# Will this change to a Trainium2 kernel pass its check?

The kernel runs 3 model parts in a row (qformer, siglip, santa) on the 8 cores of one Trainium2 chip. It is written with Tile and Bass and kept as a source tree under src/, which a build step joins into one file. The check builds it, runs it in the instruction-level simulator with the race detector on, and compares the outputs with a reference. The source before the change passes.

## The change

~~~diff
--- a/src/common/setup.py
+++ b/src/common/setup.py
@@ -20,15 +20,20 @@
         for view, source in qformer_load.first_vectors(k, k.stack):
             act.dma_start(out=view, in_=source).then_inc(k.setup_sem, 16)
         k.pid = sp.partition_id()
-        first, *others = qformer_load.own_vectors(k, p, k.stack, half)
-        for view, source in others:
-            sp.dma_start(out=view, in_=source).then_inc(k.setup_sem, 16)
+        parts = qformer_load.own_vectors(k, p, k.stack, half)
+        weights = qformer_load.own_weights(k, p)
+        for i, (t, view, source) in enumerate(weights):
+            if i == 2:
+                for v, x in parts:
+                    sp.dma_start(out=v, in_=x).then_inc(k.setup_sem, 16)
+            sp.dma_start(out=view, in_=source).then_inc(k.w_sems[i], 16)
+            s.counted(k.w_sems[i], 16, t)
         s.counted(k.setup_sem, 16 * len(k.stack.parts), k.stack.raw)
         c.fill(k, s)
         heads.zeros(k, s, p)
         s.pool.settle()
         s.pool.did(nc.gpsimd.memset(k.stack3.raw[:], 0.0))
-    return first
+        qformer_load.later_vectors(k, p, k.stack2)
 def more_vectors(k, name, queue, sem, stack, extra=()):
     parts = [*stack.parts, *[x for _, *xs in extra for x in xs]]
     with Section(k, name) as s:
--- a/src/common/vectors.py
+++ b/src/common/vectors.py
@@ -5,13 +5,16 @@
         self.rows, self.used, self.at, self.parts = rows, 0, {}, []
         self.raw = put(name + "_raw", [rows, 128], dtype)
         self.cols = put(name + "_cols", [128, rows], F32)
-    def add(self, name, src, rows, width=128, start=0, same_rows=False):
-        if not same_rows:
-            self.at[name] = (self.used, rows)
-            self.used += rows
-        r0 = self.at[name][0]
+    def add(self, name, src, rows, width=128, start=0, spread=None):
+        if name not in self.at:
+            n = 4 if spread else rows
+            self.at[name] = (self.used, n)
+            self.used += n
+        first, step = spread or (0, 1)
+        r0 = self.at[name][0] + first
         assert self.used <= self.rows, name
-        self.parts.append((self.raw[r0 : r0 + rows, start : start + width], src.rearrange("(r w) -> r w", w=width)))
+        out = self.raw[r0 : r0 + step * (rows - 1) + 1 : step, start : start + width]
+        self.parts.append((out, src.rearrange("(r w) -> r w", w=width)))
     def turn(self, k, s, bank):
         ps = k.arena.bank(bank, BF)[:, 0 : self.rows]
         a = s.pe.did(k.nc.tensor.transpose(ps, self.raw[:], k.consts.ident[0 : self.rows, 0 : self.rows]))
--- a/src/qformer/cross_attention.py
+++ b/src/qformer/cross_attention.py
@@ -3,12 +3,13 @@
 from src.qformer import heads
 from src.qformer.config import SCALE
 from src.qformer.plan import CROSS
+def queries(k, s, p):
+    ps = k.arena.bank(3)[:, 0:256]
+    a = s.pe.did(chain(k.nc, ps, [(p.w_cq[:, j, :], blocks_of(p.x_all[0], 32, j)) for j in range(6)]))
+    heads.queries(k, s, p, ps, a, "q_b_cq", 1)
 def run(k, s, p):
-    ps = k.arena.bank(5)[:, 0:256]
-    a = s.pe.did(chain(k.nc, ps, [(p.w_cq[:, j, :], blocks_of(p.x_all[0], 32, j)) for j in range(6)]))
-    marks = heads.queries(k, s, p, ps, a, "q_b_cq", 1)
     kT = p.kT[:].rearrange("p r c -> p (r c)")
-    units = [(p.qz[:, u, :], kT, marks[u]) for u in range(3)]
+    units = [(p.qz[:, u, :], kT, []) for u in range(3)]
     a = attend(k, s, units, 8, (heads.whole(lambda t: p.v[:, t, :]), []), SCALE, CROSS, k.attn.views(3, 8), heads.finish(k, s, p))
     s.hand(p.mix_give, a)
 
--- a/src/qformer/inputs.py
+++ b/src/qformer/inputs.py
@@ -8,9 +8,8 @@
     for g, (rows, tokens, slots) in enumerate(((96, slice(0, 12), slice(0, 8)), (80, slice(12, 32), slice(0, 4)), (80, slice(12, 32), slice(4, 8)))):
         ps, ins = turn_blocks(k, [p.x_nat[g][:, 128 * j : 128 * j + 128] for j in range(6)], g, rows)
         a = s.pe.did(ins)
-        line, copy = (s.act, nc.scalar.copy) if g == 1 else (s.dve, nc.vector.tensor_copy)
-        line.wait(a)
-        marks.append(line.did(copy(xT[:, :, slots, tokens], ps.rearrange("p j (c i) -> p j c i", c=slots.stop - slots.start))))
+        s.dve.wait(a)
+        marks.append(s.dve.did(nc.vector.tensor_copy(xT[:, :, slots, tokens], ps.rearrange("p j (c i) -> p j c i", c=slots.stop - slots.start))))
     return marks
 def turn_own(k, s, p, bank):
     ps, ins = turn_blocks(k, [p.x_own[:, 128 * j : 128 * j + 128] for j in range(6)], bank, 32)
--- a/src/qformer/layer.py
+++ b/src/qformer/layer.py
@@ -17,39 +17,56 @@
             line.wait(a)
         b = heads.mask_bias(k, s, p, "q_b_q", 0)
         s.act.wait(b)
-        self_attention.run(k, s, p, self_attention.project(k, s, p, marks), lambda s: memory.turn(k, s, p, a))
+        self_attention.run(k, s, p, self_attention.project(k, s, p, marks))
+        warm(k, 4)
     k.x.scatter("mix0", p.mix_got[0][:], p.mix_give[:])
 def first_out(k, p):
     with Section(k, "q_out0") as s:
-        k.norm.meet(s, p.r, p.x_give, p.xb)
+        k.norm.meet(s, p.r, p.x_give, p.xb, p.memT)
         s.pe.meet(p.w_o, 0, 1, 2)
         own = inputs.turn_own(k, s, p, 3)
+        a = memory.turn(k, s, p)
+        s.pe.wait(a)
         keys = lambda b, *tiles: memory.keys(k, s, p, b, tiles)
-        keys(0, 0, 1)
         ps, a = project(k, s, lambda c: p.w_o[:, c, :], lambda c: p.mix_got[0][:, c, :], 8, 6, 0)
         marks = []
         def rest(s):
+            marks.append(keys(0, 2, 3))
             memory.keys_out(k, s, p, 0, marks[-1])
-            memory.keys_out(k, s, p, 1, keys(1, 0, 1, 2, 3))
-        fill = [lambda s: keys(0, 2), lambda s: marks.append(keys(0, 3)), rest]
+            marks.append(keys(1, 0, 1, 2, 3))
+        fill = [lambda s: keys(0, 0), lambda s: keys(0, 1), rest]
         residual.close(k, s, p, ps, (a, own), ("q_g_a", "q_b_a", None), fill)
+        memory.keys_out(k, s, p, 1, marks[-1])
     k.x.gather("x0", p.x_all[0][:], p.x_give[:].rearrange("p j t -> p (j t)"))
     k.x.scatter("k", p.kT[:], p.k_give[:])
-def values(k, p):
-    with Section(k, "q_values") as s:
+def cross_half(k, p):
+    with Section(k, "q_cross_q") as s:
+        s.pe.meet(p.w_cq, *MEMORY)
         a = k.stack2.turn(k, s, 4)
         s.dve.wait(a)
         s.dve.did(k.nc.vector.tensor_tensor(p.xb[:], p.xb[:], k.wide("q_b_co", 32), ALU.add))
         s.pool.wait(a)
-        heads.mask_bias(k, s, p, "q_b_cq", 1)
-        memory.values(k, s, p)
+        a = heads.mask_bias(k, s, p, "q_b_cq", 1)
+        s.act.wait(a)
+        memory.values(k, s, p, 0)
+        cross_attention.queries(k, s, p)
+        memory.values(k, s, p, 1)
     k.x.scatter("v", p.v[:], p.v_give[:])
-def cross_half(k, p):
     with Section(k, "q_cross") as s:
-        k.attn.meet(s, p.mix_give, p.qz)
-        s.pe.meet(p.w_cq, p.kT, *CROSS.banks())
+        k.attn.meet(s, p.mix_give)
+        s.pe.meet(p.kT, *CROSS.banks())
         cross_attention.run(k, s, p)
     k.x.scatter("mix1", p.mix_got[1][:], p.mix_give[:])
+def second_out(k, p):
+    with Section(k, "q_out1") as s:
+        k.norm.meet(s, p.r, p.x_give, p.xb)
+        s.pe.meet(p.w_co, 0, 1, 2)
+        warm(k, 8)
+        ps, a = project(k, s, lambda c: p.w_co[:, c, :], lambda c: p.mix_got[1][:, c, :], 8, 6, 0)
+        fill = [lambda s: warm(k, 2), lambda s: warm(k, 3), lambda s: warm(k, 14)]
+        residual.close(k, s, p, ps, (a,), ("q_g_c", "q_b_c", "q_b_down"), fill)
+        k.nc.scalar.preload_act_table_set("gelu_apprx_tanh_and_others")
+    k.x.gather("x1", p.x_all[1][:], p.x_give[:].rearrange("p j t -> p (j t)"))
 def ffn(k, p, beside):
     with Section(k, "q_ffn") as s:
         beside(s)
@@ -63,16 +80,6 @@
         k.stack3.turn(k, s, 6)
         warm(k, 12)
     k.x.scatter("y", p.y_got[:], p.y_give[:])
-def second_out(k, p):
-    with Section(k, "q_out1") as s:
-        k.norm.meet(s, p.r, p.x_give, p.xb)
-        s.pe.meet(p.w_co, 0, 1, 2)
-        warm(k, 8)
-        ps, a = project(k, s, lambda c: p.w_co[:, c, :], lambda c: p.mix_got[1][:, c, :], 8, 6, 0)
-        fill = [lambda s: warm(k, 2), lambda s: warm(k, 3), lambda s: warm(k, 14)]
-        residual.close(k, s, p, ps, (a,), ("q_g_c", "q_b_c", "q_b_down"), fill)
-        k.nc.scalar.preload_act_table_set("gelu_apprx_tanh_and_others")
-    k.x.gather("x1", p.x_all[1][:], p.x_give[:].rearrange("p j t -> p (j t)"))
 def close(k, s, p):
     k.norm.meet(s, p.r, p.y0T)
     s.pe.meet(*range(5))
--- a/src/qformer/load.py
+++ b/src/qformer/load.py
@@ -8,12 +8,15 @@
         stack.add("q_" + n, k.ins["qformer_" + n][:], 6)
     return list(stack.parts)
 def own_vectors(k, p, stack, half):
-    own = own_columns(k.pid)
-    n = len(stack.parts)
+    own, n = own_columns(k.pid), len(stack.parts)
     for name in ("b_k", "b_q"):
         stack.add("q_" + name, k.ins["qformer_" + name][own], 1)
     stack.add("mask", half[k.pid, :], 1)
-    return [(p.row_v[:], k.ins["qformer_b_v"][own].unsqueeze(0)), *stack.parts[n:]]
+    return stack.parts[n:]
+def own_weights(k, p):
+    own = own_columns(k.pid)
+    parts = [(t, t[:], blocks(k, n)[:, :, own]) for n, t in (("w_k", p.w_k), ("w_q", p.w_q), ("w_v", p.w_v))]
+    return [*parts, (p.row_v, p.row_v[:], k.ins["qformer_b_v"][own].unsqueeze(0))]
 def later_vectors(k, p, stack):
     i = k.ins
     stack.add("q_b_cq", i["qformer_b_cq"][own_columns(k.pid)], 1)
@@ -25,28 +28,23 @@
     st.load(p.rows, (p.rows[:, 0:768], row("b_ck")), (p.rows[:, 768:1536], row("b_cv")))
 def tokens(k, p):
     return [(t[:], k.ins["qformer_x"][lo:hi, :]) for t, (lo, hi) in zip(p.x_nat, ((0, 96), (96, 176), (176, 256)))]
-def first(k, p, st, row_v):
-    x, own = k.ins["qformer_x"], own_columns(k.pid)
-    for n, t in (("w_q", p.w_q), ("w_v", p.w_v)):
-        st.load(t, (t[:], blocks(k, n)[:, :, own]))
-    st.load(p.row_v, row_v)
+def first(k, p, st):
+    x = k.ins["qformer_x"]
+    st.load(p.x_own, (p.x_own[0:12, :], x[bass.ds(k.pid * 12, 12), :]), (p.x_own[12:32, :], x[bass.ds(k.pid * 20 + 96, 20), :]))
     st.load(p.mem_nat, (p.mem_nat[:], k.ins["qformer_mem"][:, :]))
-    st.load(p.x_own, (p.x_own[0:12, :], x[bass.ds(k.pid * 12, 12), :]), (p.x_own[12:32, :], x[bass.ds(k.pid * 20 + 96, 20), :]))
     memory_rows(k, p, st)
     out_weights(k, "w_o", p.w_o, st)
 def out_weights(k, name, t, st):
     src = k.ins["qformer_" + name].rearrange("(j r) c -> r j c", r=192)
     st.load(t, *[(t[:, e::2, :], src[64 * e : 64 * e + 128, :, :]) for e in range(2)])
-def keys(k, p, st):
-    for half, t in enumerate(p.w_ck):
-        st.load(t, (t[:], blocks(k, "w_ck")[:, :, 384 * half : 384 * half + 384]))
-    st.load(p.w_cq, (p.w_cq[:], blocks(k, "w_cq")[:, :, own_columns(k.pid)]))
-def values(k, p, st):
-    for half, t in enumerate(p.w_cv):
-        st.load(t, (t[:], blocks(k, "w_cv")[:, :, 384 * half : 384 * half + 384]))
+def memory(k, p, st):
+    for name, pair in (("w_ck", p.w_ck), ("w_cv", p.w_cv)):
+        for half, t in enumerate(pair):
+            st.load(t, (t[:], blocks(k, name)[:, :, 384 * half : 384 * half + 384]))
+        if name == "w_ck":
+            st.load(p.w_cq, (p.w_cq[:], blocks(k, "w_cq")[:, :, own_columns(k.pid)]))
 def late(k, p, st):
     out_weights(k, "w_co", p.w_co, st)
     st.load(p.w_up, (p.w_up[:], blocks(k, "w_up")))
-def down_weights(k, p, st):
     st.load(p.w_down, (p.w_down[:], blocks(k, "w_down")))
 
--- a/src/qformer/memory.py
+++ b/src/qformer/memory.py
@@ -3,13 +3,13 @@
 from src.qformer.plan import MEMORY
 def starts(c):
     return c // 2 * 192 + c % 2 * 64
-def turn(k, s, p, free):
-    s.pe.wait(free)
-    for bank, (lo, hi) in ((MEMORY[0], (0, 8)), (7, (8, 11))):
+def turn(k, s, p):
+    for bank, (lo, hi) in zip(MEMORY, ((0, 8), (8, 11))):
         ps, ins = turn_blocks(k, [p.mem_nat[:, 128 * j : 128 * j + 128] for j in range(lo, hi)], bank, 128)
         a = s.pe.did(ins)
-        s.act.wait(a)
-        s.act.did(k.nc.scalar.copy(p.memT[:, lo:hi, :], ps))
+        s.dve.wait(a)
+        a = s.dve.did(k.nc.vector.tensor_copy(p.memT[:, lo:hi, :], ps))
+    return a
 def keys(k, s, p, b, tiles):
     nc, ps = k.nc, k.arena.bank(MEMORY[b])
     for t in tiles:
@@ -23,15 +23,13 @@
     ps = k.arena.bank(MEMORY[b])
     a = s.act.did(k.nc.scalar.copy(p.k_give[:, 4 * b : 4 * b + 4, :], ps.rearrange("p (s r) -> p s r", r=128)))
     s.hand(MEMORY[b], a)
-def values(k, s, p):
+def values(k, s, p, b):
     nc = k.nc
-    for b, bank in enumerate(MEMORY):
-        ps = k.arena.bank(bank)[:, 0:384]
-        chain(nc, ps, [(p.memT[:, j, :], p.w_cv[b][:, j, :]) for j in range(11)], stop=False)
-        a = s.pe.did(nc.tensor.matmul(ps, lhsT=k.consts.ones[0:1, :], rhs=p.rows[:, 768 + 384 * b : 1152 + 384 * b], start=False, stop=True))
-        give = p.v_give[:].rearrange("p (j e) c -> p j e c", e=2)
-        line, copy = (s.dve, nc.vector.tensor_copy) if b else (s.act, nc.scalar.copy)
-        line.wait(a)
-        for e in range(2):
-            line.did(copy(give[:, 2 * b : 2 * b + 2, e, :], ps.rearrange("p (j c) -> p j c", c=192)[:, :, 64 * e : 64 * e + 128]))
+    ps = k.arena.bank(MEMORY[b])[:, 0:384]
+    chain(nc, ps, [(p.memT[:, j, :], p.w_cv[b][:, j, :]) for j in range(11)], stop=False)
+    a = s.pe.did(nc.tensor.matmul(ps, lhsT=k.consts.ones[0:1, :], rhs=p.rows[:, 768 + 384 * b : 1152 + 384 * b], start=False, stop=True))
+    give = p.v_give[:].rearrange("p (j e) c -> p j e c", e=2)
+    s.act.wait(a)
+    for e in range(2):
+        s.act.did(nc.scalar.copy(give[:, 2 * b : 2 * b + 2, e, :], ps.rearrange("p (j c) -> p j c", c=192)[:, :, 64 * e : 64 * e + 128]))
 
--- a/src/qformer/self_attention.py
+++ b/src/qformer/self_attention.py
@@ -24,12 +24,12 @@
             act.wait(m)
             made.append(act.did(nc.scalar.copy(p.v_self[:], vps)))
     return keys, units, values, made
-def run(k, s, p, work, last):
+def run(k, s, p, work):
     keys, units, values, made = work
     values(0)
     units = [(p.qz[:, u, :], p.kT_self[:], [keys, *units[u]]) for u in range(3)]
     groups = heads.whole(lambda t: p.v_self[:, t, :])
-    fill = [lambda s: None, lambda s: values(1), lambda s: None, lambda s: None, last]
+    fill = [lambda s: None, lambda s: values(1)]
     a = attend(k, s, units, 2, (groups, made), SCALE, SELF, k.attn.views(3, 2), heads.finish(k, s, p), fill)
     s.hand(p.mix_give, a)
 
--- a/src/santa/plan.py
+++ b/src/santa/plan.py
@@ -1,7 +1,7 @@
 from src.common.arena import BF, F32
 class Plan:
     def __init__(self, m):
-        p = m.santa.put
+        p = m.early.again().put
         self.w_k, self.w_v = p("t_w_k", [128, 16, 128], BF), p("t_w_v", [128, 16, 128], BF)
         self.w_q, self.w_o = p("t_w_q", [128, 16, 256], BF), p("t_w_o", [128, 16, 256], BF)
         p = m.kept.put
--- a/src/schedule.py
+++ b/src/schedule.py
@@ -28,7 +28,7 @@
         self.early = a.region("early", 42752)
         self.outs = a.region("outs", 24576)
         self.siglip = a.region("siglip", 29120)
-        self.santa = a.region("santa", 24576)
+        self.siglip_out = a.region("siglip_out", 20736)
         self.work = a.region("work", 62 * 1024)
         self.last = self.work.again(36 * 1024)
 class State:
@@ -46,6 +46,7 @@
         self.col, self.wide = columns.col, columns.wide
         self.stream, self.warm = Stream(self), Warm(put, BF)
         self.x_sems = [tc.alloc_semaphore(f"x{i}") for i in range(3)]
+        self.w_sems = [tc.alloc_semaphore(f"w{i}") for i in range(4)]
         self.y0_all = self.nc.dram_tensor("y0_all", [256, 768], BF)
         self.y1_all = self.nc.dram_tensor("y1_all", [256, 1152], BF)
         self.w_rest = self.nc.dram_tensor("w_rest", [128, 1152], BF)
@@ -69,42 +70,39 @@
     p, s, t = QformerPlan(m), SiglipPlan(m), SantaPlan(m)
     with tc.manual_schedule():
         k.x = Exchanges(k, NAMES, [*p.shared(), *s.shared(), *t.shared(), k.y0_all, k.y1_all])
-        row_v = setup(k, p)
-        st.load(p.w_k, (p.w_k[:], qformer_load.blocks(k, "w_k")[:, :, qformer_load.own_columns(k.pid)]))
-        qformer_load.first(k, p, st, row_v)
-        qformer_load.keys(k, p, st)
+        setup(k, p)
+        qformer_load.first(k, p, st)
+        qformer_load.memory(k, p, st)
         qformer.self_half(k, p)
-        more_vectors(k, "vectors2", k.nc.sync, k.vector_sems[0], k.stack2, qformer_load.later_vectors(k, p, k.stack2) or ())
-        qformer_load.values(k, p, st)
-        first_rows, last_rows = siglip_load.out_weights(k, s, st)
+        more_vectors(k, "vectors2", k.nc.sync, k.vector_sems[0], k.stack2)
+        siglip_load.out_rest(k, st)
         qformer.first_out(k, p)
-        qformer.values(k, p)
         st.after(p.x_all[0])
         qformer_load.late(k, p, st)
-        siglip_load.vectors(k, k.stack3)
-        more_vectors(k, "vectors3", k.nc.sync, k.vector_sems[1], k.stack3, santa_load.vectors(k, t, k.stack3))
-        siglip_load.out_rest(k, st)
+        siglip_load.loads(k, s, st)
         qformer.cross_half(k, p)
         st.after(p.mix_got[1])
-        qformer_load.down_weights(k, p, st)
-        siglip_load.loads(k, s, st)
+        siglip_load.out_weights(k, s, st, slice(0, 4))
         qformer.second_out(k, p)
         st.after(p.x_all[1])
-        siglip_load.up_weights(k, s, st)
+        extra = [*siglip_load.vectors(k, k.stack3), *santa_load.vectors(k, t, k.stack3)]
+        more_vectors(k, "vectors3", k.nc.sync, k.vector_sems[1], k.stack3, extra)
         qformer.ffn(k, p, lambda sec: pack(k, sec, s))
         st.after(p.y_got)
-        first_rows()
+        siglip_load.out_weights(k, s, st, slice(4, 8))
+        siglip_load.up_weights(k, s, st)
         between(k, p, s)
         st.after(s.x_all[0])
-        last_rows()
         siglip_load.down_weights(k, s, st)
-        santa_load.cache(k, "k_past", t.k_nat, st)
+        for name, tensor in (("k_past", t.k_nat), ("v_past", t.v_nat)):
+            santa_load.cache(k, name, tensor, st)
         siglip.attention(k, s)
+        st.after(s.mix_got)
+        santa_load.loads(k, t, st, ("w_k", "w_v"))
         siglip.out(k, s)
         santa.turn_keys(k, t)
         st.after(s.x_all[1])
-        santa_load.cache(k, "v_past", t.v_nat, st)
-        santa_load.loads(k, t, st, ("w_k", "w_v", "w_q", "w_o"))
+        santa_load.loads(k, t, st, ("w_q", "w_o"))
         siglip.ffn(k, s)
         last(k, s, t)
         store(k, k.outs[0], k.y0_all)
--- a/src/siglip/attention.py
+++ b/src/siglip/attention.py
@@ -12,7 +12,7 @@
     for i, bank in enumerate((4, 5, 6, 3)):
         ps = k.arena.bank(bank)[0:108, 0:256]
         a = pe.did(chain(nc, ps, [(p.w_qkv[:, j, i, :], blocks_of(p.x_all[0], 32, j)) for j in range(9)]))
-        bias = k.col(f"s_pack{i}", parts=108)
+        bias = k.col("s_pack", i, parts=108)
         if i % 2:
             s.act.wait(a)
             marks.append(s.act.did(nc.scalar.activation(p.qk[:, i, :], ps, ACT.Identity, bias=bias)))
--- a/src/siglip/load.py
+++ b/src/siglip/load.py
@@ -13,21 +13,20 @@
     src = k.ins["siglip_w_o"].rearrange("(r h d) c -> h r d c", r=8, h=2)
     out = k.w_rest.rearrange("(h r e) c -> h r e c", h=2, r=8)
     st.load(k.w_rest, *[(out[h], src[h, :, 64:72, :]) for h in range(2)], run=1152)
-def out_weights(k, p, st):
-    src = k.ins["siglip_w_o"].rearrange("(r h d) c -> r h d c", r=8, h=2)
-    block = lambda t, i, r: (t[:, i, :], src[r, :, 0:64, :])
-    return lambda: st.load(p.w_o[0], *[block(p.w_o[0], i, i) for i in range(4)], run=1152), lambda: st.load(
-        p.w_o[1], *[block(p.w_o[1], i, 4 + i) for i in range(4)], (p.w_o[1][:, 4, :], k.w_rest[:, :]), reads=[k.w_rest], run=1152)
+def out_weights(k, p, st, cores):
+    src = k.ins["siglip_w_o"].rearrange("(r h d) c -> h d r c", r=8, h=2)
+    t = p.w_o[cores.start // 4]
+    parts = [(t[64 * h : 64 * h + 64, 0:4, :], src[h, 0:64, cores, :]) for h in range(2)]
+    rest = [(t[:, 4, :], k.w_rest[:, :])] if cores.stop == 8 else []
+    st.load(t, *parts, *rest, reads=[k.w_rest] if rest else ())
 def vectors(k, stack):
     i = k.ins
     for n in ("g_a", "b_a", "b_o", "g_m", "b_m", "b_down"):
         stack.add("s_" + n, i["siglip_" + n][:], 9)
-    for h in range(2):
-        for e, n in enumerate(("b_q", "b_k")):
-            name = f"s_pack{2 * h + e}"
-            at = 36 * (2 * h + e)
-            stack.add(name, i["siglip_" + n][72 * h : 72 * h + 72], 1, 72)
-            stack.add(name, i["siglip_b_v"][at : at + 36], 1, 36, start=72, same_rows=True)
+    stack.add("s_pack", i["siglip_b_q"][:], 2, 72, spread=(0, 2))
+    stack.add("s_pack", i["siglip_b_k"][:], 2, 72, spread=(1, 2))
+    stack.add("s_pack", i["siglip_b_v"][:], 4, 36, start=72, spread=(0, 1))
     stack.add("s_b_up", i["siglip_b_up"][0:512], 4)
     stack.add("s_b_up4", i["siglip_b_up"][512:538], 1, 26)
+    return ()
 
--- a/src/siglip/plan.py
+++ b/src/siglip/plan.py
@@ -7,9 +7,9 @@
         self.w_qkv = p("s_w_qkv", [128, 9, 4, 108], BF)
         self.w_up = p("s_w_up", [128, 9, 538], BF)
         self.w_down = p("s_w_down", [128, 5, 1152], BF)
-        p = m.santa.again().put
+        p = m.early.again(24576).put
         self.w_raw = [p(f"s_raw_{n}", [128, 9, 144], BF) for n in ("q", "k", "v")]
-        p = m.early.again().put
+        p = m.siglip_out.put
         self.w_o = [p("s_w_o0", [128, 4, 1152], BF), p("s_w_o1", [128, 5, 1152], BF)]
         p = m.kept.put
         self.y1T = p("s_y1T", [128, 9, 32], BF)
~~~

## Review

The change moves weights, tiles and waits across many files of src/, and src/schedule.py holds the order of sections and the regions. How do the regions, semaphores and stages of src/schedule.py stand before the change?

~~~text
$ cat -n src/schedule.py | sed -n '1,80p'
1	from src.common.arena import BF, F32, Arena
2	from src.common.attend import Scratch
3	from src.common.consts import Consts
4	from src.common.exchange import Exchanges
5	from src.common.lines import Section
6	from src.common.norm import Norm
7	from src.common.rows_out import natural, store
8	from src.common.setup import more_vectors, setup
9	from src.common.stream import Stream
10	from src.common.warm import Warm
11	from src.common.vectors import Columns, Stack
12	from src.qformer import layer as qformer
13	from src.qformer import load as qformer_load
14	from src.qformer.plan import Plan as QformerPlan
15	from src.santa import layer as santa
16	from src.santa import load as santa_load
17	from src.santa import residual as santa_residual
18	from src.santa.plan import Plan as SantaPlan
19	from src.siglip import layer as siglip
20	from src.siglip import load as siglip_load
21	from src.siglip import residual as siglip_residual
22	from src.siglip.pack import pack
23	from src.siglip.plan import Plan as SiglipPlan
24	NAMES = ("k", "v", "mix0", "x0", "mix1", "x1", "y", "y0", "s_x0", "s_mix", "s_x1", "s_y", "y1", "t_res", "t_h", "t_q", "t_mix", "t_y")
25	class Memory:
26	    def __init__(self, a):
27	        self.kept = a.region("kept", 25 * 1024)
28	        self.early = a.region("early", 42752)
29	        self.outs = a.region("outs", 24576)
30	        self.siglip = a.region("siglip", 29120)
31	        self.santa = a.region("santa", 24576)
32	        self.work = a.region("work", 62 * 1024)
33	        self.last = self.work.again(36 * 1024)
34	class State:
35	    def __init__(self, tc, ins, outs):
36	        self.tc, self.nc, self.ins, self.outs = tc, tc.nc, ins, outs
37	        self.arena = Arena(self.nc)
38	        self.memory = m = Memory(self.arena)
39	        put = m.kept.put
40	        self.sems = {n: tc.alloc_semaphore("line_" + n) for n in ("pe", "act", "dve", "pool")}
41	        self.eye_sem, self.setup_sem, self.v_row_sem = (tc.alloc_semaphore(n) for n in ("eye", "setup", "v_row"))
42	        self.vector_sems = [tc.alloc_semaphore(f"vectors{i}") for i in range(2)]
43	        self.consts, self.norm, self.attn = Consts(self, put), Norm(put), Scratch(put)
44	        self.stack, self.stack2, self.stack3 = Stack(put, "stack", 21), Stack(put, "stack2", 40), Stack(put, "stack3", 100)
45	        columns = Columns(self.stack, self.stack2, self.stack3)
46	        self.col, self.wide = columns.col, columns.wide
47	        self.stream, self.warm = Stream(self), Warm(put, BF)
48	        self.x_sems = [tc.alloc_semaphore(f"x{i}") for i in range(3)]
49	        self.y0_all = self.nc.dram_tensor("y0_all", [256, 768], BF)
50	        self.y1_all = self.nc.dram_tensor("y1_all", [256, 1152], BF)
51	        self.w_rest = self.nc.dram_tensor("w_rest", [128, 1152], BF)
52	def between(k, p, s):
53	    with Section(k, "q_end") as sec:
54	        a = qformer.close(k, sec, p)
55	        siglip_residual.enter(k, sec, s, p.y0T, a)
56	    k.x.gather("s_x0", s.x_all[0][:], siglip.flat(s.x_give))
57	    natural(k, "y0_rows", p.y0T, p.y0, 6, (3,))
58	    k.x.gather_rows("y0", k.y0_all[:, :], p.y0[:])
59	def last(k, s, t):
60	    with Section(k, "s_end") as sec:
61	        santa_residual.enter(k, sec, t, s.y1T, siglip.close(k, sec, s))
62	    k.x.gather("t_h", t.h_all[:], siglip.flat(t.h_give))
63	    k.x.scatter("t_res", t.res_got[:], t.res_give[:].rearrange("p (s f) -> p s f", s=8))
64	    natural(k, "y1_rows", s.y1T, s.y1, 9, (4, 5))
65	    k.x.gather_rows("y1", k.y1_all[:, :], s.y1[:])
66	def run(tc, ins, outs):
67	    k = State(tc, ins, outs)
68	    m, st = k.memory, k.stream
69	    p, s, t = QformerPlan(m), SiglipPlan(m), SantaPlan(m)
70	    with tc.manual_schedule():
71	        k.x = Exchanges(k, NAMES, [*p.shared(), *s.shared(), *t.shared(), k.y0_all, k.y1_all])
72	        row_v = setup(k, p)
73	        st.load(p.w_k, (p.w_k[:], qformer_load.blocks(k, "w_k")[:, :, qformer_load.own_columns(k.pid)]))
74	        qformer_load.first(k, p, st, row_v)
75	        qformer_load.keys(k, p, st)
76	        qformer.self_half(k, p)
77	        more_vectors(k, "vectors2", k.nc.sync, k.vector_sems[0], k.stack2, qformer_load.later_vectors(k, p, k.stack2) or ())
78	        qformer_load.values(k, p, st)
79	        first_rows, last_rows = siglip_load.out_weights(k, s, st)
80	        qformer.first_out(k, p)
~~~

The change calls a method named counted on the section. What do Section, meet, counted, hand and did of src/common/lines.py do, and which waits do they create?

~~~text
$ cat -n src/common/lines.py | sed -n '1,47p'
1	import re
2	class Line:
3	    def __init__(self, engine, sem, psum):
4	        self.engine, self.sem, self.psum, self.n = engine, sem, psum, 0
5	    def did(self, ins):
6	        ins.then_inc(self.sem, 1)
7	        self.n += 1
8	        return self, self.n
9	    def wait(self, *marks):
10	        for line, n in marks:
11	            self.engine.wait_ge(line.sem, n)
12	    def meet(self, *tensors):
13	        tensors = [self.psum[t] if isinstance(t, int) else t for t in tensors]
14	        self.engine.clobber_nop([self.engine.lower_ap(t[:]) for t in tensors])
15	    def settle(self):
16	        if self.n:
17	            self.engine.wait_ge(self.sem, self.n)
18	class Section:
19	    def __init__(self, k, name):
20	        self.k, self.name, self.done, self.handed = k, name, {}, set()
21	        nc, psum = k.nc, k.arena.psum
22	        engines = {"pe": nc.tensor, "act": nc.scalar, "dve": nc.vector, "pool": nc.gpsimd}
23	        self.pe, self.act, self.dve, self.pool = (Line(e, k.sems[n], psum) for n, e in engines.items())
24	        self.lines = self.pe, self.act, self.dve, self.pool
25	    def hand(self, tensor, *marks):
26	        tensor = self.k.arena.psum[tensor] if isinstance(tensor, int) else tensor
27	        for line, n in marks:
28	            self.done.setdefault((line.sem, n), []).append(tensor[:])
29	        self.handed.add(tensor.name)
30	    def counted(self, sem, total, *tensors):
31	        self.done[(sem, total)] = [t[:] for t in tensors]
32	        self.handed.update(t.name for t in tensors)
33	    def __enter__(self):
34	        self.guard = self.k.tc.tile_critical(name=self.name, done=self.done)
35	        self.guard.__enter__()
36	        return self
37	    def __exit__(self, kind, value, trace):
38	        if kind is None:
39	            tensors = self.k.arena.tensors
40	            for line in self.lines:
41	                if not line.n:
42	                    continue
43	                body = " ".join(str(i) for i in self.k.nc.cur_bb.bb.instructions if str(i.engine) == str(line.engine.engine))
44	                named = dict.fromkeys(re.findall(r"sym_ap\(([^)]*)\)", body))
45	                rest = [tensors[n][:] for n in named if n in tensors and n not in self.handed]
46	                self.done.setdefault((line.sem, line.n), []).extend(rest)
47	        return self.guard.__exit__(kind, value, trace)
~~~

Lines 26 to 33 of src/schedule.py gave the regions and lines 52 to 80 the stages; src/common/lines.py lines 30 to 46 showed that counted and the section end fill a done table for tile_critical. How do regions, again and the PSUM banks of src/common/arena.py place tiles?

~~~text
$ cat -n src/common/arena.py | sed -n '1,39p'
1	from concourse import mybir
2	BF = mybir.dt.bfloat16
3	F32 = mybir.dt.float32
4	SIZE = {BF: 2, F32: 4}
5	SLAB = 206 * 1024
6	class Arena:
7	    def __init__(self, nc):
8	        self.nc = nc
9	        self.base = (nc.sbuf_base + 31) // 32 * 32
10	        self.slab = nc.alloc_sbuf_tensor("slab", [128, SLAB], mybir.dt.uint8)
11	        self.top = 0
12	        self.psum = [nc.alloc_psum_tensor(f"bank{i}", [128, 512], F32) for i in range(8)]
13	        self.tensors = {t.name: t for t in self.psum}
14	    def at(self, name, shape, dtype, offset):
15	        n = SIZE[dtype]
16	        for s in shape[1:]:
17	            n *= s
18	        end = offset + (n + 31) // 32 * 32
19	        assert end <= SLAB, f"{name} ends at {end}, past the slab"
20	        t = self.nc.alloc_sbuf_tensor_at(name, list(shape), dtype, offset=self.base + offset)
21	        self.tensors[t.name] = t
22	        return t, end
23	    def region(self, name, size):
24	        r = Region(self, name, self.top, size)
25	        self.top += size
26	        assert self.top <= SLAB, f"{name} ends at {self.top}"
27	        return r
28	    def bank(self, i, dtype=F32):
29	        ap = self.psum[i][:]
30	        return ap if dtype == F32 else ap.bitcast(dtype)
31	class Region:
32	    def __init__(self, arena, name, start, size):
33	        self.arena, self.name, self.start, self.size, self.top = arena, name, start, size, start
34	    def put(self, name, shape, dtype):
35	        t, self.top = self.arena.at(name, shape, dtype, self.top)
36	        assert self.top <= self.start + self.size, f"{name} ends at {self.top - self.start} of {self.size} in {self.name}"
37	        return t
38	    def again(self, offset=0):
39	        return Region(self.arena, self.name, self.start + offset, self.size - offset)
~~~

The lines of src/schedule.py up to 80 named the early stages, and the later ones from 81 on were not yet printed. In what order do the remaining loads and stages of run stand before the change?

~~~text
$ cat -n src/schedule.py | sed -n '80,115p'
80	        qformer.first_out(k, p)
81	        qformer.values(k, p)
82	        st.after(p.x_all[0])
83	        qformer_load.late(k, p, st)
84	        siglip_load.vectors(k, k.stack3)
85	        more_vectors(k, "vectors3", k.nc.sync, k.vector_sems[1], k.stack3, santa_load.vectors(k, t, k.stack3))
86	        siglip_load.out_rest(k, st)
87	        qformer.cross_half(k, p)
88	        st.after(p.mix_got[1])
89	        qformer_load.down_weights(k, p, st)
90	        siglip_load.loads(k, s, st)
91	        qformer.second_out(k, p)
92	        st.after(p.x_all[1])
93	        siglip_load.up_weights(k, s, st)
94	        qformer.ffn(k, p, lambda sec: pack(k, sec, s))
95	        st.after(p.y_got)
96	        first_rows()
97	        between(k, p, s)
98	        st.after(s.x_all[0])
99	        last_rows()
100	        siglip_load.down_weights(k, s, st)
101	        santa_load.cache(k, "k_past", t.k_nat, st)
102	        siglip.attention(k, s)
103	        siglip.out(k, s)
104	        santa.turn_keys(k, t)
105	        st.after(s.x_all[1])
106	        santa_load.cache(k, "v_past", t.v_nat, st)
107	        santa_load.loads(k, t, st, ("w_k", "w_v", "w_q", "w_o"))
108	        siglip.ffn(k, s)
109	        last(k, s, t)
110	        store(k, k.outs[0], k.y0_all)
111	        santa.attention_half(k, t)
112	        store(k, k.outs[1], k.y1_all)
113	        santa.out_half(k, t)
114	        k.nc.sync.dma_start(out=outs[2].rearrange("b (s c) -> b s c", s=8), in_=t.y_all[:])
115	        k.x.close()
~~~

The change drops the santa region, puts santa weights in early again and s_raw tiles behind offset 24576 of early. Which tiles and sizes does src/qformer/plan.py put in early and in the other regions?

~~~text
$ cat -n src/qformer/plan.py | sed -n '1,42p'
1	from src.common.arena import BF, F32
2	from src.common.attend import Rings
3	SELF = Rings(rows=(0, 1), shifted=(2, 3), sums=(5,), outputs=(4,))
4	CROSS = Rings(rows=(0, 1), shifted=(2, 3), sums=(5,), outputs=(4, 6))
5	MEMORY = (6, 5)
6	class Plan:
7	    def __init__(self, m):
8	        p = m.early.put
9	        self.x_nat = [p("x_nat0", [96, 768], BF), p("x_nat1", [80, 768], BF), p("x_nat2", [80, 768], BF)]
10	        self.x_own = p("x_own", [32, 768], BF)
11	        self.mem_nat = p("mem_nat", [128, 1408], BF)
12	        self.w_ck, self.w_cv = ([p(f"{n}{half}", [128, 11, 384], BF) for half in (0, 1)] for n in ("w_ck", "w_cv"))
13	        p = m.outs.put
14	        self.w_o, self.w_co = (p(n, [128, 8, 768], BF) for n in ("w_o", "w_co"))
15	        p = m.kept.put
16	        self.y0T = p("y0T", [128, 6, 32], BF)
17	        self.y0 = p("y0", [32, 768], BF)
18	        p = m.work.put
19	        self.w_q, self.w_k, self.w_v, self.w_cq = (p(n, [128, 6, 128], BF) for n in ("w_q", "w_k", "w_v", "w_cq"))
20	        self.w_up = p("w_up", [128, 6, 384], BF)
21	        self.w_down = p("w_down", [128, 3, 768], BF)
22	        self.xT = p("xT", [128, 6, 256], BF)
23	        self.memT = p("memT", [128, 11, 128], BF)
24	        self.row_v, self.rows = p("q_row_v", [1, 128], BF), p("q_rows", [1, 768 * 2], BF)
25	        self.masked_bias = p("masked_bias", [128, 2], F32)
26	        self.qz = p("qz", [128, 3, 128], BF)
27	        self.kT = p("kT", [128, 8, 128], BF)
28	        self.v = p("v", [128, 8, 128], BF)
29	        self.kT_self = p("kT_self", [128, 256], BF)
30	        self.v_self = p("v_self", [128, 2, 128], BF)
31	        self.k_give, self.v_give = p("k_give", [128, 8, 128], BF), p("v_give", [128, 8, 128], BF)
32	        self.mix_give = p("mix_give", [128, 8, 32], BF)
33	        self.mix_got = [p(f"mix_got{n}", [128, 8, 32], BF) for n in (0, 1)]
34	        self.xb = p("xb", [128, 6, 32], F32)
35	        self.r = p("r", [128, 6, 32], F32)
36	        self.x_give = p("x_give", [128, 6, 32], BF)
37	        self.x_all = [p(f"x_all{n}", [128, 8, 6 * 32], BF) for n in (0, 1)]
38	        self.hid = p("hid", [128, 3, 256], BF)
39	        self.y_give = p("y_give", [128, 8, 6 * 32], BF)
40	        self.y_got = p("y_got", [128, 8, 6 * 32], BF)
41	    def shared(self):
42	        return [self.kT, self.v, *self.mix_got, *self.x_all, self.y_got]
~~~

The early list of src/qformer/plan.py puts w_cv from 25856 to 42752 (4608+1536+2816+2*8448 ahead), and the change issues siglip_load.loads ahead of cross_half, which now reads w_cv. Which tiles does loads of src/siglip/load.py write?

~~~text
$ cat -n src/siglip/load.py | sed -n '1,32p'
1	def blocks(k, name):
2	    return k.ins["siglip_" + name].rearrange("(j p) c -> p j c", p=128)
3	def loads(k, p, st):
4	    for t, name in zip(p.w_raw, ("w_q", "w_k", "w_v")):
5	        st.load(t, (t[:], blocks(k, name)))
6	def up_weights(k, p, st):
7	    st.load(p.w_up, (p.w_up[:], blocks(k, "w_up")))
8	def down_weights(k, p, st):
9	    src = k.ins["siglip_w_down"]
10	    whole = src[0:512, :].rearrange("(j p) c -> p j c", p=128)
11	    st.load(p.w_down, (p.w_down[:, 0:4, :], whole), (p.w_down[0:26, 4, :], src[512:538, :]))
12	def out_rest(k, st):
13	    src = k.ins["siglip_w_o"].rearrange("(r h d) c -> h r d c", r=8, h=2)
14	    out = k.w_rest.rearrange("(h r e) c -> h r e c", h=2, r=8)
15	    st.load(k.w_rest, *[(out[h], src[h, :, 64:72, :]) for h in range(2)], run=1152)
16	def out_weights(k, p, st):
17	    src = k.ins["siglip_w_o"].rearrange("(r h d) c -> r h d c", r=8, h=2)
18	    block = lambda t, i, r: (t[:, i, :], src[r, :, 0:64, :])
19	    return lambda: st.load(p.w_o[0], *[block(p.w_o[0], i, i) for i in range(4)], run=1152), lambda: st.load(
20	        p.w_o[1], *[block(p.w_o[1], i, 4 + i) for i in range(4)], (p.w_o[1][:, 4, :], k.w_rest[:, :]), reads=[k.w_rest], run=1152)
21	def vectors(k, stack):
22	    i = k.ins
23	    for n in ("g_a", "b_a", "b_o", "g_m", "b_m", "b_down"):
24	        stack.add("s_" + n, i["siglip_" + n][:], 9)
25	    for h in range(2):
26	        for e, n in enumerate(("b_q", "b_k")):
27	            name = f"s_pack{2 * h + e}"
28	            at = 36 * (2 * h + e)
29	            stack.add(name, i["siglip_" + n][72 * h : 72 * h + 72], 1, 72)
30	            stack.add(name, i["siglip_b_v"][at : at + 36], 1, 36, start=72, same_rows=True)
31	    stack.add("s_b_up", i["siglip_b_up"][0:512], 4)
32	    stack.add("s_b_up4", i["siglip_b_up"][512:538], 1, 26)
~~~

The region lines of src/common/arena.py 38 to 39 showed that again places a new tile list over the same bytes from an offset. Which shapes do the tiles of src/siglip/plan.py have, and which regions hold them?

~~~text
$ cat -n src/siglip/plan.py | sed -n '1,30p'
1	from src.common.arena import BF, F32
2	from src.common.attend import Rings
3	ATTEND = Rings(rows=(0, 1), shifted=(2, 3), sums=(5,), outputs=(6, 4))
4	class Plan:
5	    def __init__(self, m):
6	        p = m.siglip.put
7	        self.w_qkv = p("s_w_qkv", [128, 9, 4, 108], BF)
8	        self.w_up = p("s_w_up", [128, 9, 538], BF)
9	        self.w_down = p("s_w_down", [128, 5, 1152], BF)
10	        p = m.santa.again().put
11	        self.w_raw = [p(f"s_raw_{n}", [128, 9, 144], BF) for n in ("q", "k", "v")]
12	        p = m.early.again().put
13	        self.w_o = [p("s_w_o0", [128, 4, 1152], BF), p("s_w_o1", [128, 5, 1152], BF)]
14	        p = m.kept.put
15	        self.y1T = p("s_y1T", [128, 9, 32], BF)
16	        self.y1 = p("s_y1", [32, 1152], BF)
17	        p = m.work.again().put
18	        self.x_all = [p(f"s_x_all{n}", [128, 8, 9 * 32], BF) for n in (0, 1)]
19	        self.mix_got = p("s_mix_got", [128, 9, 32], BF)
20	        self.y_got = p("s_y_got", [128, 8, 9 * 32], BF)
21	        self.qk = p("s_qk", [108, 4, 256], BF)
22	        self.v = p("s_v", [128, 2, 144], BF)
23	        self.mix_give, self.ext_give = p("s_mix_give", [128, 8, 32], BF), p("s_ext_give", [40, 8, 32], BF)
24	        self.r = p("s_r", [128, 9, 32], F32)
25	        self.xb = p("s_xb", [128, 9, 32], F32)
26	        self.x_give = p("s_x_give", [128, 9, 32], BF)
27	        self.hid = p("s_hid", [128, 5, 256], BF)
28	        self.y_give = p("s_y_give", [128, 8, 9 * 32], BF)
29	    def shared(self):
30	        return [*self.x_all, self.mix_got, self.y_got]
~~~

The change makes two tiles share bytes within early, and the check may refuse or run such an overlap. Which pages of docs/ speak of it?

~~~text
$ grep -rnE 'clobber|alloc_sbuf_tensor_at|overlap|stale' docs
(library or docs, not printed)
~~~

The documentation hits pointed to docs/trainium-docs/programming-models/02-tile.md lines 48 and 154 to 170. How does Tile order a body's accesses against those outside it, and what does a done entry or a clobber_nop wait for?

~~~text
$ cat -n docs/trainium-docs/programming-models/02-tile.md | sed -n '138,190p'
(library or docs, not printed)
~~~

The values are made in a section that the change merges with the cross queries. Which waits and banks does src/qformer/memory.py have before the change, in turn, keys, keys_out and values?

~~~text
$ cat -n src/qformer/memory.py | sed -n '1,36p'
1	from src.common.matmul import chain
2	from src.common.turn import turn_blocks
3	from src.qformer.plan import MEMORY
4	def starts(c):
5	    return c // 2 * 192 + c % 2 * 64
6	def turn(k, s, p, free):
7	    s.pe.wait(free)
8	    for bank, (lo, hi) in ((MEMORY[0], (0, 8)), (7, (8, 11))):
9	        ps, ins = turn_blocks(k, [p.mem_nat[:, 128 * j : 128 * j + 128] for j in range(lo, hi)], bank, 128)
10	        a = s.pe.did(ins)
11	        s.act.wait(a)
12	        s.act.did(k.nc.scalar.copy(p.memT[:, lo:hi, :], ps))
13	def keys(k, s, p, b, tiles):
14	    nc, ps = k.nc, k.arena.bank(MEMORY[b])
15	    for t in tiles:
16	        at, here = starts(4 * b + t), ps[:, 128 * t : 128 * t + 128]
17	        w, col = p.w_ck[at // 384], at % 384
18	        chain(nc, here, [(w[:, j, col : col + 128], p.memT[:, j, :]) for j in range(11)], stop=False)
19	        ins = nc.tensor.matmul(here, lhsT=p.rows[:, at : 128 + at], rhs=k.consts.ones[0:1, :], start=False, stop=True)
20	    return s.pe.did(ins)
21	def keys_out(k, s, p, b, ready):
22	    s.act.wait(ready)
23	    ps = k.arena.bank(MEMORY[b])
24	    a = s.act.did(k.nc.scalar.copy(p.k_give[:, 4 * b : 4 * b + 4, :], ps.rearrange("p (s r) -> p s r", r=128)))
25	    s.hand(MEMORY[b], a)
26	def values(k, s, p):
27	    nc = k.nc
28	    for b, bank in enumerate(MEMORY):
29	        ps = k.arena.bank(bank)[:, 0:384]
30	        chain(nc, ps, [(p.memT[:, j, :], p.w_cv[b][:, j, :]) for j in range(11)], stop=False)
31	        a = s.pe.did(nc.tensor.matmul(ps, lhsT=k.consts.ones[0:1, :], rhs=p.rows[:, 768 + 384 * b : 1152 + 384 * b], start=False, stop=True))
32	        give = p.v_give[:].rearrange("p (j e) c -> p j e c", e=2)
33	        line, copy = (s.dve, nc.vector.tensor_copy) if b else (s.act, nc.scalar.copy)
34	        line.wait(a)
35	        for e in range(2):
36	            line.did(copy(give[:, 2 * b : 2 * b + 2, e, :], ps.rearrange("p (j c) -> p j c", c=192)[:, :, 64 * e : 64 * e + 128]))
~~~

Lines 3 to 5 of src/siglip/load.py load s_raw, which in the changed source overlaps w_cv0, with w_cv0 read afterwards. Which library files judge a read of bytes whose owner changed?

~~~text
$ grep -rnE '[Uu]ninitiali[sz]ed|never written|owned by|another tensor|stale read|overwritten by' lib/concourse
(library or docs, not printed)
~~~

The library hits pointed to lib/concourse/bass_interp_rust.pyi lines 453 to 465, where a switch, on by default, makes reads of unwritten or foreign bytes raise. What exactly counts as another tensor's bytes there?

~~~text
$ cat -n lib/concourse/bass_interp_rust.pyi | sed -n '440,480p'
(library or docs, not printed)
~~~

ShadowMemory in bass_interp_rust.pyi, with its switch check_uninitialized_reads on as by default, makes a read of bytes last written through a different tensor raise. Does the changed kernel stop at the read of w_cv0 in the merged cross section?

## Verdict

1. The change moves s_raw q, k, v from region santa into early at 24576 and moves the values of the memory from their own section into cross_half.
2. Offsets in early: w_cv0 starts at 3*1536 + 1536 + 2816 + 2*8448 = 25856 and ends at 34304. Each s_raw tile takes 9*144*2 = 2592 bytes, so the three fill 24576 to 32352. Shared with w_cv0: 25856 to 32352, in all of q, k and v but the first 1280 bytes of q.
3. Before: santa was a region apart, and qformer.values stood before siglip_load.loads.
4. Now: siglip_load.loads stands after late and before cross_half, whose first section reads w_cv[0] in memory.values(0). As written, s_raw is loaded first and the matmuls come behind it. That order is likely kept, hence likely no race, but it is the wrong one.
5. With the switch at its default, ShadowMemory raises when the bytes read were last written through another tensor. The read of w_cv0 on PE likely fires.
6. Other hazards: memT copies in first_out are waited on by PE through s.pe.wait(a); siglip_out holds 9216 + 11520 = 20736; the regions sum to 206272 of 210944. Still open: whether the step-2 partition slice in Stack.add is accepted, weighed as likely accepted.

Forecast: bad read.

## The check

~~~text
tile_stack_qformer_siglip_santa.py: 42 modules, 1377 lines
E   concourse.bass_interp.WorkerFailure: Worker process crashed during simulation: 1 (exit code 1), 2 (exit code 1), 3 (exit code 1), 4 (exit code 1), 5 (exit code 1), 6 (exit code 1), 7 (exit code 1), 8 (exit code 1)
E   Worker 1 raised RuntimeError: Attempt to read data for sbuf tensor timed_kernel/w_cv0_121 (id: 34) accessed memory that's potentially conflicting with
E     - timed_kernel/s_raw_q_159 (debug: Some(OpDebugInfo(OpDebugInfoData { op_name: None, tensorizer_id: None, filename: Some("tile_stack_qformer_siglip_santa.py"), lineno: Some(23), bass_funcname: Some("common_arena__Arena.at"), kernel_name: Some("test_tile_stack_qformer_siglip_santa:timed_kernel"), 
E    [len(self.mem_ids) = 112]
E   caused by RuntimeError: in instruction I-741: OpDebugInfo(OpDebugInfoData { op_name: None, tensorizer_id: None, filename: Some("tile_stack_qformer_siglip_santa.py"), lineno: Some(47), bass_funcname: Some("common_matmul__chain"), kernel_name: Some("test_tile_stack_qformer_siglip_santa:timed_kernel"), 
E   (The other workers' errors are in this exception's `raised`, and on stderr.)
1 failed
~~~

## Finding the cause

The run raised on a read of w_cv0 whose bytes s_raw_q had written, so the answer to the question is yes. Which lines read x_nat, or call turn_own, turn_x or memory.turn, so that the first bytes of early are known to be free by then?

~~~text
$ grep -rnE 'x_nat|x_own|mem_nat|turn_own|turn_x|memory\.turn|early' src
src/schedule.py:28:        self.early = a.region("early", 42752)
src/common/setup.py:9:        for t, sem, (view, source) in zip(p.x_nat, k.x_sems, qformer_load.tokens(k, p)):
src/qformer/layer.py:14:        marks = inputs.turn_x(k, s, p)
src/qformer/layer.py:27:        own = inputs.turn_own(k, s, p, 3)
src/qformer/layer.py:28:        a = memory.turn(k, s, p)
src/qformer/inputs.py:4:def turn_x(k, s, p):
src/qformer/inputs.py:9:        ps, ins = turn_blocks(k, [p.x_nat[g][:, 128 * j : 128 * j + 128] for j in range(6)], g, rows)
src/qformer/inputs.py:14:def turn_own(k, s, p, bank):
src/qformer/inputs.py:15:    ps, ins = turn_blocks(k, [p.x_own[:, 128 * j : 128 * j + 128] for j in range(6)], bank, 32)
src/qformer/plan.py:8:        p = m.early.put
src/qformer/plan.py:9:        self.x_nat = [p("x_nat0", [96, 768], BF), p("x_nat1", [80, 768], BF), p("x_nat2", [80, 768], BF)]
src/qformer/plan.py:10:        self.x_own = p("x_own", [32, 768], BF)
src/qformer/plan.py:11:        self.mem_nat = p("mem_nat", [128, 1408], BF)
src/qformer/memory.py:8:        ps, ins = turn_blocks(k, [p.mem_nat[:, 128 * j : 128 * j + 128] for j in range(lo, hi)], bank, 128)
src/qformer/load.py:30:    return [(t[:], k.ins["qformer_x"][lo:hi, :]) for t, (lo, hi) in zip(p.x_nat, ((0, 96), (96, 176), (176, 256)))]
src/qformer/load.py:33:    st.load(p.x_own, (p.x_own[0:12, :], x[bass.ds(k.pid * 12, 12), :]), (p.x_own[12:32, :], x[bass.ds(k.pid * 20 + 96, 20), :]))
src/qformer/load.py:34:    st.load(p.mem_nat, (p.mem_nat[:], k.ins["qformer_mem"][:, :]))
src/santa/plan.py:4:        p = m.early.again().put
src/siglip/plan.py:10:        p = m.early.again(24576).put
~~~

The message names s_raw_q, placed by the changed src/siglip/plan.py, and w_cv0, placed by src/qformer/plan.py. How do the stages of the changed src/schedule.py stand, from setup to the loads for santa, as the order decides which tile owns the bytes?

~~~text
$ cat -n src/schedule.py | sed -n '66,113p'
66	    k.x.gather_rows("y1", k.y1_all[:, :], s.y1[:])
67	def run(tc, ins, outs):
68	    k = State(tc, ins, outs)
69	    m, st = k.memory, k.stream
70	    p, s, t = QformerPlan(m), SiglipPlan(m), SantaPlan(m)
71	    with tc.manual_schedule():
72	        k.x = Exchanges(k, NAMES, [*p.shared(), *s.shared(), *t.shared(), k.y0_all, k.y1_all])
73	        setup(k, p)
74	        qformer_load.first(k, p, st)
75	        qformer_load.memory(k, p, st)
76	        qformer.self_half(k, p)
77	        more_vectors(k, "vectors2", k.nc.sync, k.vector_sems[0], k.stack2)
78	        siglip_load.out_rest(k, st)
79	        qformer.first_out(k, p)
80	        st.after(p.x_all[0])
81	        qformer_load.late(k, p, st)
82	        siglip_load.loads(k, s, st)
83	        qformer.cross_half(k, p)
84	        st.after(p.mix_got[1])
85	        siglip_load.out_weights(k, s, st, slice(0, 4))
86	        qformer.second_out(k, p)
87	        st.after(p.x_all[1])
88	        extra = [*siglip_load.vectors(k, k.stack3), *santa_load.vectors(k, t, k.stack3)]
89	        more_vectors(k, "vectors3", k.nc.sync, k.vector_sems[1], k.stack3, extra)
90	        qformer.ffn(k, p, lambda sec: pack(k, sec, s))
91	        st.after(p.y_got)
92	        siglip_load.out_weights(k, s, st, slice(4, 8))
93	        siglip_load.up_weights(k, s, st)
94	        between(k, p, s)
95	        st.after(s.x_all[0])
96	        siglip_load.down_weights(k, s, st)
97	        for name, tensor in (("k_past", t.k_nat), ("v_past", t.v_nat)):
98	            santa_load.cache(k, name, tensor, st)
99	        siglip.attention(k, s)
100	        st.after(s.mix_got)
101	        santa_load.loads(k, t, st, ("w_k", "w_v"))
102	        siglip.out(k, s)
103	        santa.turn_keys(k, t)
104	        st.after(s.x_all[1])
105	        santa_load.loads(k, t, st, ("w_q", "w_o"))
106	        siglip.ffn(k, s)
107	        last(k, s, t)
108	        store(k, k.outs[0], k.y0_all)
109	        santa.attention_half(k, t)
110	        store(k, k.outs[1], k.y1_all)
111	        santa.out_half(k, t)
112	        k.nc.sync.dma_start(out=outs[2].rearrange("b (s c) -> b s c", s=8), in_=t.y_all[:])
113	        k.x.close()
~~~

The message concerns one read only and names s_raw_q; beyond the change itself, line 10 of the changed src/siglip/plan.py was so far seen in the grep. Which lines place s_raw and s_w_o now?

~~~text
$ cat -n src/siglip/plan.py | sed -n '1,30p'
1	from src.common.arena import BF, F32
2	from src.common.attend import Rings
3	ATTEND = Rings(rows=(0, 1), shifted=(2, 3), sums=(5,), outputs=(6, 4))
4	class Plan:
5	    def __init__(self, m):
6	        p = m.siglip.put
7	        self.w_qkv = p("s_w_qkv", [128, 9, 4, 108], BF)
8	        self.w_up = p("s_w_up", [128, 9, 538], BF)
9	        self.w_down = p("s_w_down", [128, 5, 1152], BF)
10	        p = m.early.again(24576).put
11	        self.w_raw = [p(f"s_raw_{n}", [128, 9, 144], BF) for n in ("q", "k", "v")]
12	        p = m.siglip_out.put
13	        self.w_o = [p("s_w_o0", [128, 4, 1152], BF), p("s_w_o1", [128, 5, 1152], BF)]
14	        p = m.kept.put
15	        self.y1T = p("s_y1T", [128, 9, 32], BF)
16	        self.y1 = p("s_y1", [32, 1152], BF)
17	        p = m.work.again().put
18	        self.x_all = [p(f"s_x_all{n}", [128, 8, 9 * 32], BF) for n in (0, 1)]
19	        self.mix_got = p("s_mix_got", [128, 9, 32], BF)
20	        self.y_got = p("s_y_got", [128, 8, 9 * 32], BF)
21	        self.qk = p("s_qk", [108, 4, 256], BF)
22	        self.v = p("s_v", [128, 2, 144], BF)
23	        self.mix_give, self.ext_give = p("s_mix_give", [128, 8, 32], BF), p("s_ext_give", [40, 8, 32], BF)
24	        self.r = p("s_r", [128, 9, 32], F32)
25	        self.xb = p("s_xb", [128, 9, 32], F32)
26	        self.x_give = p("s_x_give", [128, 9, 32], BF)
27	        self.hid = p("s_hid", [128, 5, 256], BF)
28	        self.y_give = p("s_y_give", [128, 8, 9 * 32], BF)
29	    def shared(self):
30	        return [*self.x_all, self.mix_got, self.y_got]
~~~

The changed src/siglip/plan.py puts s_raw at line 10 behind 24576 of early, and src/schedule.py loads it at line 82, ahead of cross_half at line 83. Does the run pass with the three tiles over bytes whose readers are turn_x, turn_own and memory.turn?

The message names a read of w_cv0 whose bytes were last written as s_raw_q, in a matmul of chain. Line 10 of src/siglip/plan.py starts s_raw at 24576 of early. With 2592 bytes each, the tiles reach 32352, and w_cv0 lies from 25856 to 34304. In src/schedule.py the loads of s_raw stand at line 82, while the values that read w_cv0 now run in cross_half at line 83. The matmuls find s_raw there. The moved values, the loads moved ahead of cross_half and the new offset set it off together. From offset 0 the three tiles end at 7776, over x_nat, x_own and mem_nat, which end at 8960 and are read in turn_x, turn_own and memory.turn, called at lines 14, 27 and 28 of src/qformer/layer.py, ahead of these loads.

~~~diff
--- a/src/siglip/plan.py
+++ b/src/siglip/plan.py
@@ -7,7 +7,7 @@
         self.w_qkv = p("s_w_qkv", [128, 9, 4, 108], BF)
         self.w_up = p("s_w_up", [128, 9, 538], BF)
         self.w_down = p("s_w_down", [128, 5, 1152], BF)
-        p = m.early.again(24576).put
+        p = m.early.again().put
         self.w_raw = [p(f"s_raw_{n}", [128, 9, 144], BF) for n in ("q", "k", "v")]
         p = m.siglip_out.put
         self.w_o = [p("s_w_o0", [128, 4, 1152], BF), p("s_w_o1", [128, 5, 1152], BF)]
~~~

The check likely passes: s_raw keeps its early load, the santa weights over the same bytes are loaded behind siglip.attention, after pack has read s_raw in q_ffn, and w_cv0 keeps its bytes until the values have read them.

~~~text
tile_stack_qformer_siglip_santa.py: 42 modules, 1377 lines
Relative error of output 0 in the simulator: 3.465e-03
Relative error of output 1 in the simulator: 4.517e-03
Relative error of output 2 in the simulator: 5.242e-03
1 passed
~~~

## Why

The change put the three s_raw tiles at 24576 of region early (line 10 of src/siglip/plan.py), partly over w_cv0 (25856 to 34304). It also moved their loads ahead of cross_half (lines 82 and 83 of the changed src/schedule.py) and the values, which read w_cv0, into cross_half. The run raised in a matmul of chain: a read of w_cv0 conflicted with s_raw_q. With s_raw at offset 0 of early and that order kept, the check passed. No run changed the order at 24576, so the moves of loads and values were not tested singly.

For s_raw, a load written between the load of w_cv0 and its read made that read raise on the shared bytes, while in both passing versions each load that reused bytes shared with s_raw was written behind the reads of the earlier tile.

Read before the verdict: src/schedule.py:1-80, src/common/lines.py:1-47, src/common/arena.py:1-39, src/schedule.py:80-115, src/qformer/plan.py:1-42, src/siglip/load.py:1-32, src/siglip/plan.py:1-30, docs/trainium-docs/programming-models/02-tile.md:138-190, src/qformer/memory.py:1-36, lib/concourse/bass_interp_rust.pyi:440-480.
